# Will this change to a Trainium2 kernel pass its check?

The kernel runs 3 model parts in a row (electra, cnx2, lstm) on the 8 cores of one Trainium2 chip. It is written with Tile and Bass and kept as a source tree under src/, which a build step joins into one file. The check builds it, runs it in the instruction-level simulator with the race detector on, and compares the outputs with a reference. The source before the change passes.

## The change

~~~diff
--- a/src/common/columns.py
+++ b/src/common/columns.py
@@ -12,13 +12,6 @@
         self.spans[key] = (self.used, n)
         self.used += n
         assert self.used <= P
-    def add_side_by_side(self, key, *vectors):
-        at = 0
-        for v in vectors:
-            self.parts.append((self.rows[self.used : self.used + 1, at : at + v.shape[0]], v.unsqueeze(0)))
-            at += v.shape[0]
-        self.spans[key] = (self.used, 1)
-        self.used += 1
     def loads(self, queue):
         return [(queue, self.rows, self.parts)]
     def turn(self, psum):
--- a/src/electra/load.py
+++ b/src/electra/load.py
@@ -5,12 +5,12 @@
     ins = kit.ins
     weight = lambda name: ins[f"electra_w_{name}"].rearrange("(k p) n -> p k n", p=P)
     x = [("act" if i % 2 else "sp", kit.tile(f"x_sb{i}"), [(kit.tile(f"x_sb{i}")[:], ins["electra_x"][i * P : (i + 1) * P, :])]) for i in range(TILES)]
+    bias = ("act", kit.b_qk, [(kit.b_qk[:, i * HEAD : (i + 1) * HEAD], ins[f"electra_b_{name}"].unsqueeze(0)) for i, name in enumerate("qk")])
     qk = ("act", kit.w_qk, [(kit.w_qk[:, :, 0:HEAD], weight("q")), (kit.w_qk[:, :, HEAD:], weight("k"))])
     v = ("sp", kit.w_v, [(kit.w_v[:], weight("v"))])
-    return x + [qk, v, ("sp", kit.b_v, [(kit.b_v[:], ins["electra_b_v"].unsqueeze(0))])]
+    return [bias, qk] + x + [v, ("sp", kit.b_v, [(kit.b_v[:], ins["electra_b_v"].unsqueeze(0))])]
 def vectors(kit):
     cols = Columns(kit, "e")
-    cols.add_side_by_side("b_qk", kit.ins["electra_b_q"], kit.ins["electra_b_k"])
     cols.add("b_up", kit.ins["electra_b_up"])
     return cols
 def own_rows(kit):
--- a/src/electra/plan.py
+++ b/src/electra/plan.py
@@ -6,7 +6,7 @@
         Buffer("w_qk", [P, KD, 2 * HEAD], BF, "start", "qkv"),
         Buffer("w_v", [P, KD, HEAD], BF, "start", "qkv"),
         Buffer("b_v", [1, HEAD], BF, "start", "qkv"),
-        Buffer("e_rows", [P, P], BF, "start", "qkv"),
+        Buffer("e_rows", [P, P], BF, "start", "mix"),
         Buffer("e_cols", [P, P], F32, "start", "ffn"),
         Buffer("x_own", [OWN, DIM], BF, "start", "mix"),
         Buffer("e_w_o", [HEAD, 8, DIM], BF, "start", "mix"),
@@ -19,7 +19,7 @@
         Buffer("e_w_up", [P, KD, HID], BF, "start", "ffn"),
         Buffer("e_w_down", [P, KH, DIM], BF, "start", "ffn"),
         Buffer("xT", [P, KD, ROWS], BF, "qkv", "qkv"),
-        Buffer("b_q_scaled", [P, 1], F32, "qkv", "qkv"),
+        Buffer("b_qk", [1, P], BF, "start", "qkv"),
         Buffer("qT", [HEAD, ROWS], BF, "qkv", "attend"),
         Buffer("kT", [HEAD, ROWS], BF, "qkv", "attend"),
         Buffer("v", [P, TILES, HEAD], BF, "qkv", "attend"),
--- a/src/electra/qkv.py
+++ b/src/electra/qkv.py
@@ -1,5 +1,5 @@
 from src.common.order import side_by_side
-from src.common.kit import ACT, ALU, F32, P
+from src.common.kit import ACT, F32, P
 from src.common.turns import turn
 from src.electra.config import HEAD, KD, ROWS, SCALE, TILES
 def run(kit, psum):
@@ -8,14 +8,13 @@
         ps = turn(kit, psum, kit.tile(f"x_sb{i}")[:], KD)
         copy = nc.scalar.copy if i % 2 else nc.vector.tensor_copy
         copy(xT[:, :, i * P : (i + 1) * P], ps)
-    kit.e_col.turn(psum)
-    nc.vector.tensor_scalar(kit.b_q_scaled[:], kit.e_col("b_qk"), SCALE, None, ALU.mult)
     for lo, n in ((0, 512), (512, 128)):
         ps = psum.tile([P, 512], F32, name="qk_ps", tag="one")
+        nc.tensor.matmul(ps[:, 0:n], lhsT=kit.b_qk[:], rhs=kit.ones_row[:, 0:n], start=True, stop=False)
         for k in range(KD):
-            nc.tensor.matmul(ps[:, 0:n], lhsT=kit.w_qk[:, k, :], rhs=xT[:, k, lo : lo + n], start=k == 0, stop=k == KD - 1)
-        q = nc.scalar.activation(qT[:, lo : lo + n], ps[0:HEAD, 0:n], ACT.Identity, bias=kit.b_q_scaled[0:HEAD, :], scale=SCALE)
-        k = nc.vector.tensor_scalar(kT[:, lo : lo + n], ps[HEAD:P, 0:n], kit.e_col("b_qk", lo=HEAD), None, ALU.add)
+            nc.tensor.matmul(ps[:, 0:n], lhsT=kit.w_qk[:, k, :], rhs=xT[:, k, lo : lo + n], start=False, stop=k == KD - 1)
+        q = nc.scalar.activation(qT[:, lo : lo + n], ps[0:HEAD, 0:n], ACT.Copy, scale=SCALE)
+        k = nc.vector.tensor_copy(kT[:, lo : lo + n], ps[HEAD:P, 0:n])
         side_by_side(kit, k, q)
 def values(kit, psum):
     nc = kit.nc
--- a/src/schedule.py
+++ b/src/schedule.py
@@ -40,11 +40,9 @@
     psum.use(one=[0, 1, 2, 3, 4, 5, 6])
     warm.spin(kit, psum, 8)
     columns = [electra_load.vectors(kit), cnx2_load.vectors(kit), lstm_load.vectors(kit)]
-    stream.run(columns[0].loads("act"))
-    for early in (kit.w_qk[0:1, 0, 0:16], kit.e_rows[0:1, 0:16]):
-        stream.hold(early)
     everyones, own = lstm_load.small(kit)
-    stream.run(columns[1].loads("pool") + columns[2].loads("pool"))
+    for c in columns:
+        stream.run(c.loads("pool"))
     stream.run(electra_load.own_rows(kit) + electra_load.rest(kit) + cnx2_load.gains(kit) + everyones + lstm_load.back(kit, 0, 1))
     qkv.run(kit, psum)
     psum.use(two=[0, 2], mix=[4], turn=[6, 7])
@@ -53,7 +51,7 @@
     mix.send(kit, ex)
     stream.hold(kit.mix_out[0:1, 0, 0:16])
     stream.run(electra_load.last(kit) + cnx2_load.first(kit) + own + lstm_load.back(kit, 2, 3))
-    for c in columns[1:]:
+    for c in columns:
         c.turn(psum)
     taps.build(kit, 0, range(3))
     warm.spin(kit, psum, 6)
~~~

## Review

Nothing has been printed yet beyond the diff, which moves the q and k biases into a matmul and reorders loads. This read asks in which order src/schedule.py runs loads, holds, phases and column turns.

~~~text
$ cat -n src/schedule.py | sed -n '1,80p'
1	from concourse import bass, mybir
2	from src.common import consts, warm, zone
3	from src.common.arena import Arena
4	from src.common.exchange import Exchange
5	from src.common.kit import BF, Kit
6	from src.common.psum import Banks
7	from src.common.stream import Stream
8	from src.electra import attention, ffn, load as electra_load, mix, out as electra_out, plan as electra_plan, qkv
9	from src.cnx2 import down, enter, load as cnx2_load, out as cnx2_out, plan as cnx2_plan, taps, up
10	from src.cnx2.config import BLOCKS, HALO, HALVES, KD, MAIN, WINDOW
11	from src.cnx2.conv import Conv, send
12	from src.lstm import load as lstm_load, plan as lstm_plan, start, tables
13	from src.electra.config import HEAD, OWN
14	from src.lstm import gates
15	from src.lstm.chunks import CHUNKS, PIECES
16	from src.lstm.config import DIM, KIN, TRAIL
17	from src.lstm.pipeline import Pipeline
18	ENGINES = {getattr(mybir.EngineType, x) for x in ("PE", "Activation", "DVE", "Pool", "SP")}
19	def run(tc, ins, outs):
20	    kit = Kit(tc, ins, outs)
21	    ex = Exchange(kit, 48)
22	    with tc.tile_pool(name="arena", bufs=1) as pool, tc.tile_pool(name="work", bufs=2) as work, tc.tile_pool(name="banks", bufs=1, space=bass.MemoryType.PSUM) as banks:
23	        kit.sb = Arena(pool, consts.buffers() + electra_plan.buffers() + cnx2_plan.buffers() + lstm_plan.buffers())
24	        psum = Banks(banks)
25	        zone.lay_out(kit, heads=HEAD, own=OWN, blocks=KD * MAIN, width=KD * WINDOW, trail=TRAIL)
26	        ex.landing("zone", "size_in0", "size_in1", "y1T_in")
27	        ex.landing(*[f"part_in{i}" for i in range(len(CHUNKS) - 1)], *[f"{name}{c.q}" for c in CHUNKS for name in ("o_in", "hT_in")])
28	        ex.landing_in_dram("y0_d", [640, 512], BF)
29	        ex.landing_in_dram("y1_d", [384, 768], BF)
30	        for c in CHUNKS[:-2]:
31	            ex.landing_in_dram(f"y2_d{c.q}", [c.rows, DIM], BF)
32	        with ex.open(), tc.manual_schedule(engines=ENGINES):
33	            stream = Stream(kit)
34	            first_layer(kit, ex, work, psum, stream)
35	            second_layer(kit, ex, work, psum, stream)
36	            third_layer(kit, ex, work, psum, stream)
37	def first_layer(kit, ex, work, psum, stream):
38	    stream.run(electra_load.first(kit))
39	    consts.build(kit)
40	    psum.use(one=[0, 1, 2, 3, 4, 5, 6])
41	    warm.spin(kit, psum, 8)
42	    columns = [electra_load.vectors(kit), cnx2_load.vectors(kit), lstm_load.vectors(kit)]
43	    stream.run(columns[0].loads("act"))
44	    for early in (kit.w_qk[0:1, 0, 0:16], kit.e_rows[0:1, 0:16]):
45	        stream.hold(early)
46	    everyones, own = lstm_load.small(kit)
47	    stream.run(columns[1].loads("pool") + columns[2].loads("pool"))
48	    stream.run(electra_load.own_rows(kit) + electra_load.rest(kit) + cnx2_load.gains(kit) + everyones + lstm_load.back(kit, 0, 1))
49	    qkv.run(kit, psum)
50	    psum.use(two=[0, 2], mix=[4], turn=[6, 7])
51	    attention.run(kit, work, psum)
52	    psum.use(one=[0, 1, 2, 3, 4, 5, 6])
53	    mix.send(kit, ex)
54	    stream.hold(kit.mix_out[0:1, 0, 0:16])
55	    stream.run(electra_load.last(kit) + cnx2_load.first(kit) + own + lstm_load.back(kit, 2, 3))
56	    for c in columns[1:]:
57	        c.turn(psum)
58	    taps.build(kit, 0, range(3))
59	    warm.spin(kit, psum, 6)
60	    mix.run(kit, work, psum)
61	    ffn.up(kit, psum)
62	    taps.build(kit, 0, range(3, 6))
63	    ffn.down(kit, work, psum)
64	    stream.run(cnx2_load.rest(kit))
65	def second_layer(kit, ex, work, psum, stream):
66	    nc = kit.nc
67	    psum.use(one=[0, 1, 2], sum=[3, 6], two=[4], small=[6])
68	    enter.run(kit, psum)
69	    conv = Conv(kit, psum, 0)
70	    for half in HALVES:
71	        conv.run(half)
72	    for b in range(BLOCKS):
73	        send(kit, work, psum, ex, b, conv)
74	        stream.hold(kit.tile(f"h_out{b}")[0:1, 5, 0:16])
75	        if b == 0:
76	            stream.run(lstm_load.drive(kit, 0, 1, 2, 3))
77	        else:
78	            stream.run(lstm_load.projection(kit) + lstm_load.down(kit))
79	        if b == 0:
80	            enter.residual(kit, 0, kit.taken0, 0, WINDOW, masked=True)
~~~

The order is loads first, consts, warm, columns, holds, qkv, attention, mix.send, then turns of columns[1:]. This read asks how Stream queues loads and what a hold does on its queues.

~~~text
$ cat -n src/common/stream.py | sed -n '1,60p'
1	RING = 24
2	class Stream:
3	    def __init__(self, kit):
4	        self.kit, self.turn = kit, 0
5	        self.ring = [kit.tc.alloc_semaphore(f"stream{i}") for i in range(RING)]
6	    def load(self, queue, tile, parts):
7	        if queue == "pool":
8	            for dst, src in parts:
9	                self.kit.nc.gpsimd.dma_start(out=dst, in_=src)
10	            return
11	        tc, engine = self.kit.tc, {"sp": self.kit.nc.sync, "act": self.kit.nc.scalar}[queue]
12	        sem = self.ring[self.turn % RING]
13	        self.turn += 1
14	        with tc.tile_critical(name=f"load{self.turn}", done={(sem, 16 * len(parts)): [tile]}):
15	            for dst, src in parts:
16	                engine.dma_start(out=dst, in_=src).then_inc(sem, 16)
17	    def hold(self, sign):
18	        self.kit.nc.sync.dma_start(out=self.kit.held[:], in_=sign)
19	    def run(self, loads):
20	        for queue, tile, parts in loads:
21	            self.load(queue, tile, parts)
~~~

Each non-pool load takes one of 24 semaphores in turn, and a hold is a sync-queue DMA. This read asks how src/common/arena.py places buffers by their first and last phase, and whether phase names are ordered there.

~~~text
$ cat -n src/common/arena.py | sed -n '1,80p'
1	from concourse import mybir
2	STAGES = (
3	    "start", "qkv", "attend", "mix", "ffn", "enter", "conv0", "up0", "down0", "conv1", "up1", "down1", "leave", "drive", "steps", "tail",
4	)
5	ALIGN = 32
6	CAPACITY = 176 * 1024
7	class Buffer:
8	    def __init__(self, name, shape, dtype, born, dies):
9	        self.name, self.shape, self.dtype = name, list(shape), dtype
10	        self.born, self.dies = STAGES.index(born), STAGES.index(dies)
11	        size = mybir.dt.size(dtype)
12	        for d in shape[1:]:
13	            size *= d
14	        self.size, self.offset = -(-size // ALIGN) * ALIGN, None
15	def place(buffers):
16	    placed = []
17	    for b in buffers:
18	        at = 0
19	        for other in sorted(placed, key=lambda o: o.offset):
20	            together = other.born <= b.dies and b.born <= other.dies
21	            if together and at < other.offset + other.size and other.offset < at + b.size:
22	                at = other.offset + other.size
23	        b.offset = at
24	        placed.append(b)
25	    return max(b.offset + b.size for b in buffers)
26	def assign(buffers):
27	    life = lambda b: b.dies - b.born
28	    orders = (lambda b: -b.size, lambda b: -life(b) * b.size, lambda b: (-life(b), -b.size), lambda b: (b.born, -b.size), lambda b: (-b.dies, -b.size))
29	    keys = [lambda b, key=key: (life(b) < len(STAGES) - 1, key(b)) for key in orders]
30	    best = min(keys, key=lambda key: place(sorted(buffers, key=key)))
31	    top = place(sorted(buffers, key=best))
32	    need = max(sum(b.size for b in buffers if b.born <= s <= b.dies) for s in range(len(STAGES)))
33	    assert top <= CAPACITY, f"the arena needs {top} bytes a partition, {need} at the fullest stage"
34	    return top
35	class Arena:
36	    def __init__(self, pool, plans):
37	        self.pool, self.tiles = pool, {}
38	        self.plan = {b.name: b for b in plans}
39	        assert len(self.plan) == len(plans), "a name is planned twice"
40	        self.top = assign(plans)
41	    def __getitem__(self, name):
42	        if name not in self.tiles:
43	            b = self.plan[name]
44	            self.tiles[name] = self.pool.tile(b.shape, b.dtype, name=name, offset=b.offset)
45	        return self.tiles[name]
~~~

Arena packs by stage lifetimes against 176 KiB. This read asks which e_rows slices Columns writes, and what its turn reads and writes.

~~~text
$ cat -n src/common/columns.py | sed -n '1,50p'
1	from src.common.kit import BF, P
2	class Columns:
3	    def __init__(self, kit, name):
4	        self.kit, self.rows, self.cols = kit, kit.sb[f"{name}_rows"], kit.sb[f"{name}_cols"]
5	        kit.t[f"{name}_col"] = self
6	        kit.nc.vector.memset(self.rows[:], 0.0)
7	        self.used, self.spans, self.parts = 0, {}, []
8	    def add(self, key, vector):
9	        src = vector if len(vector.shape) == 2 else vector.rearrange("(n w) -> n w", w=P)
10	        n = src.shape[0]
11	        self.parts.append((self.rows[self.used : self.used + n, :], src))
12	        self.spans[key] = (self.used, n)
13	        self.used += n
14	        assert self.used <= P
15	    def add_side_by_side(self, key, *vectors):
16	        at = 0
17	        for v in vectors:
18	            self.parts.append((self.rows[self.used : self.used + 1, at : at + v.shape[0]], v.unsqueeze(0)))
19	            at += v.shape[0]
20	        self.spans[key] = (self.used, 1)
21	        self.used += 1
22	    def loads(self, queue):
23	        return [(queue, self.rows, self.parts)]
24	    def turn(self, psum):
25	        ps = psum.tile([P, 1024], BF, name="cols_ps", tag="one")
26	        self.kit.nc.tensor.transpose(ps[:, 0:P], self.rows[:], self.kit.ident[:])
27	        self.kit.nc.vector.tensor_copy(self.cols[:], ps[:, 0:P])
28	    def __call__(self, key, i=0, lo=0, hi=P):
29	        start, n = self.spans[key]
30	        return self.cols[lo:hi, start + i : start + i + 1]
31	    def span(self, key):
32	        start, n = self.spans[key]
33	        return self.cols[:, start : start + n]
~~~

e_rows is read by one transpose in turn. The Arena print showed that placement follows sizes and stages. This read asks which buffers src/electra/plan.py declares, with births, deaths and sizes.

~~~text
$ cat -n src/electra/plan.py | sed -n '1,60p'
1	from src.common.arena import Buffer
2	from src.common.kit import BF, F32, P
3	from src.electra.config import DIM, HEAD, HID, KD, KH, OWN, ROWS, SPREAD, TILES
4	def buffers():
5	    return [Buffer(f"x_sb{i}", [P, DIM], BF, "start", "qkv") for i in range(TILES)] + [
6	        Buffer("w_qk", [P, KD, 2 * HEAD], BF, "start", "qkv"),
7	        Buffer("w_v", [P, KD, HEAD], BF, "start", "qkv"),
8	        Buffer("b_v", [1, HEAD], BF, "start", "qkv"),
9	        Buffer("e_rows", [P, P], BF, "start", "qkv"),
10	        Buffer("e_cols", [P, P], F32, "start", "ffn"),
11	        Buffer("x_own", [OWN, DIM], BF, "start", "mix"),
12	        Buffer("e_w_o", [HEAD, 8, DIM], BF, "start", "mix"),
13	        Buffer("e_b_o", [1, DIM], BF, "start", "mix"),
14	        Buffer("e_b_down", [1, DIM], BF, "start", "ffn"),
15	        Buffer("e_g_a", [SPREAD, DIM], BF, "start", "mix"),
16	        Buffer("e_b_a", [SPREAD, DIM], BF, "start", "mix"),
17	        Buffer("e_g_m", [SPREAD, DIM], BF, "start", "ffn"),
18	        Buffer("e_b_m", [SPREAD, DIM], BF, "start", "ffn"),
19	        Buffer("e_w_up", [P, KD, HID], BF, "start", "ffn"),
20	        Buffer("e_w_down", [P, KH, DIM], BF, "start", "ffn"),
21	        Buffer("xT", [P, KD, ROWS], BF, "qkv", "qkv"),
22	        Buffer("b_q_scaled", [P, 1], F32, "qkv", "qkv"),
23	        Buffer("qT", [HEAD, ROWS], BF, "qkv", "attend"),
24	        Buffer("kT", [HEAD, ROWS], BF, "qkv", "attend"),
25	        Buffer("v", [P, TILES, HEAD], BF, "qkv", "attend"),
26	        Buffer("pT", [P, TILES, ROWS], BF, "attend", "attend"),
27	        Buffer("mix_out", [HEAD, 8, OWN], BF, "attend", "mix"),
28	        Buffer("x1", [OWN, DIM], BF, "mix", "ffn"),
29	        Buffer("x1T", [P, KD, OWN], BF, "ffn", "ffn"),
30	        Buffer("e_hid", [P, KH, OWN], BF, "ffn", "ffn"),
31	        Buffer("y0", [OWN, DIM], BF, "ffn", "tail"),
32	    ]
~~~

Arena placement depends on each Buffer in all plans; e_rows now lives to mix. This grep asks what constants set each size in src/.

~~~text
$ grep -rnE '^[A-Z][A-Za-z_, 0-9]* = ' src
src/electra/config.py:1:ROWS, DIM, HID, HEAD = 640, 512, 2048, 64
src/electra/config.py:2:TILES = ROWS // 128
src/electra/config.py:3:KD = DIM // 128
src/electra/config.py:4:KH = HID // 128
src/electra/config.py:5:FIRST = 256
src/electra/config.py:6:MAIN, HALO, EXTRA = 48, 3, 32
src/electra/config.py:7:WINDOW = MAIN + 2 * HALO
src/electra/config.py:8:OWN = WINDOW + EXTRA
src/electra/config.py:9:SPREAD = 96
src/electra/config.py:10:SCALE = 0.125
src/electra/config.py:11:EPS = 1e-5
src/cnx2/config.py:1:ROWS, DIM, HID = 384, 768, 384
src/cnx2/config.py:2:ALL_HID = 3072
src/cnx2/config.py:3:BLOCKS = 2
src/cnx2/config.py:4:KD, KH = DIM // 128, HID // 128
src/cnx2/config.py:5:MAIN, HALO, TAPS = 48, 3, 7
src/cnx2/config.py:6:WINDOW = MAIN + 2 * HALO
src/cnx2/config.py:7:EPS = 1e-6
src/cnx2/config.py:8:HALVES = (slice(0, 3), slice(3, 6))
src/cnx2/config.py:9:WIDTHS = (WINDOW, MAIN)
src/schedule.py:18:ENGINES = {getattr(mybir.EngineType, x) for x in ("PE", "Activation", "DVE", "Pool", "SP")}
src/common/kit.py:2:BF, F32 = mybir.dt.bfloat16, mybir.dt.float32
src/common/kit.py:3:ACT = mybir.ActivationFunctionType
src/common/kit.py:4:ALU = mybir.AluOpType
src/common/kit.py:5:AX = mybir.AxisListType
src/common/kit.py:6:CORES = 8
src/common/kit.py:7:P = 128
src/common/kit.py:8:STORE = 1024
src/common/arena.py:2:STAGES = (
src/common/arena.py:5:ALIGN = 32
src/common/arena.py:6:CAPACITY = 176 * 1024
src/common/stream.py:1:RING = 24
src/common/psum.py:2:BANK = 2048
src/common/psum.py:3:IDLE = 7
src/common/exchange.py:3:GROUP = [list(range(CORES))]
src/common/shards.py:1:CORES = ("core_a", "core_b", "hbm")
src/lstm/gates.py:3:TAGS = ("gates_a", "gates_b")
src/lstm/step.py:4:LOW, HIGH = slice(0, GROUP), slice(GROUP, P)
src/lstm/config.py:1:STEPS, BATCH, DIM, HID = 12, 32, 1536, 384
src/lstm/config.py:2:CELLS, GROUPS, GROUP = 192, 3, 64
(60 lines in all)
~~~

This read asks which LSTM buffers, sizes and stages weigh in the arena from start to mix, against 180224 bytes.

~~~text
$ cat -n src/lstm/plan.py | sed -n '1,60p'
1	from src.common.arena import Buffer
2	from src.common.kit import BF, F32, P
3	from src.lstm.chunks import CHUNKS, PIECES
4	from src.lstm.config import BATCH, CELLS, DIM, GATES, HID, K, KH, STEPS, TRAIL, WIDE
5	def buffers():
6	    out = [
7	        Buffer("l_rows", [P, P], BF, "start", "mix"),
8	        Buffer("l_cols", [P, P], F32, "start", "tail"),
9	        Buffer("w_back", [P, K, GATES], BF, "start", "steps"),
10	        Buffer("w_in", [P, K, GATES], BF, "start", "steps"),
11	        Buffer("b_in", [1, GATES], BF, "start", "steps"),
12	        Buffer("h0", [BATCH, DIM], BF, "start", "drive"),
13	        Buffer("c0", [BATCH, CELLS], BF, "start", "drive"),
14	        Buffer("h0T", [P, K, BATCH], BF, "start", "steps"),
15	        Buffer("cell", [P, WIDE], F32, "start", "steps"),
16	        Buffer("zone", [P, STEPS * TRAIL], BF, "start", "tail"),
17	        Buffer("l_w_o", [P, K, CELLS], BF, "enter", "tail"),
18	        Buffer("l_b_o", [1, CELLS], BF, "start", "tail"),
19	        Buffer("w_mup", [P, K, HID], BF, "enter", "tail"),
20	        Buffer("w_mdown", [P, KH, DIM], BF, "enter", "tail"),
21	        Buffer("norm8", [8, 3, CELLS], BF, "start", "tail"),
22	    ]
23	    for n in PIECES:
24	        out += [
25	            Buffer(f"pick{n}", [8, 8 * n], BF, "conv1", "tail"),
26	            Buffer(f"vectors{n}", [8 * n, 2, CELLS], BF, "conv1", "tail"),
27	            Buffer(f"spread{n}", [8 * n, 15 * n], BF, "conv1", "tail"),
28	            Buffer(f"mean{n}", [8 * n, 8 * n], F32, "conv1", "tail"),
29	        ]
30	    out += [Buffer(f"part_in{i}", [P, DIM], BF, "start", "tail") for i in range(len(CHUNKS) - 1)]
31	    for c in CHUNKS:
32	        q = c.q
33	        out += [
34	            Buffer(f"x_cols{q}", [P, CELLS], BF, "drive", "tail"),
35	            Buffer(f"rest{q}", [P, CELLS], F32, "steps", "tail"),
36	            Buffer(f"o_out{q}", [P, CELLS], F32, "steps", "tail"),
37	            Buffer(f"normed{q}", [c.rows, CELLS], BF, "steps", "tail"),
38	            Buffer(f"o_in{q}", [c.rows, CELLS], F32, "start", "tail"),
39	            Buffer(f"y2_{q}", [c.rows, CELLS], BF, "steps", "tail"),
40	            Buffer(f"hT_out{q}", [P, K, c.piece], BF, "steps", "tail"),
41	            Buffer(f"hT_in{q}", [P, 8, K, c.piece], BF, "start", "tail"),
42	            Buffer(f"m_hid{q}", [P, KH, c.rows], BF, "steps", "tail"),
43	            Buffer(f"part_out{q}", [P, DIM], BF, "steps", "tail"),
44	        ]
45	    return out
~~~

This read asks which buffers src/cnx2/plan.py declares and which live from start to mix.

~~~text
$ cat -n src/cnx2/plan.py | sed -n '1,40p'
1	from src.common.arena import Buffer
2	from src.common.kit import BF, F32, P
3	from src.cnx2.config import BLOCKS, DIM, HID, KD, KH, MAIN, ROWS, TAPS, WIDTHS, WINDOW
4	def buffers():
5	    out = [
6	        Buffer("c_rows", [P, P], BF, "start", "mix"),
7	        Buffer("c_cols", [P, P], F32, "start", "leave"),
8	        Buffer("edge", [P, WINDOW], F32, "start", "conv0"),
9	        Buffer("u0", [P, 4, WINDOW], BF, "enter", "conv0"),
10	        Buffer("x1_full", [P, KD, WINDOW], F32, "down0", "conv1"),
11	        Buffer("y1", [MAIN, DIM], BF, "leave", "tail"),
12	        Buffer("y1T_in", [P, 8, KD, MAIN], BF, "start", "tail"),
13	        Buffer("plain", [P, KD, ROWS], F32, "up0", "down1"),
14	    ]
15	    for b in range(BLOCKS):
16	        w = WIDTHS[b]
17	        last = "leave" if b else "down1"
18	        out += [
19	            Buffer(f"c_g_a{b}", [MAIN, DIM], BF, "start", f"conv{b}"),
20	            Buffer(f"c_b_a{b}", [MAIN, DIM], BF, "start", f"conv{b}"),
21	            Buffer(f"c_w_up{b}", [P, KD, HID], BF, "enter" if b else "start", f"up{b}"),
22	            Buffer(f"c_w_down{b}", [P, KH, DIM], BF, "enter" if b else "start", f"down{b}"),
23	            Buffer(f"diag{b}", [P, KD, TAPS, P], BF, "conv0" if b else "start", f"conv{b}"),
24	            Buffer(f"bl{b}", [P, KD], F32, "enter", f"down{b}"),
25	            Buffer(f"xb{b}", [P, KD, w], F32, "enter" if b == 0 else "conv1", f"down{b}"),
26	            Buffer(f"h_out{b}", [P, KD, MAIN], BF, f"conv{b}", f"up{b}"),
27	            Buffer(f"hid{b}", [P, KH, ROWS], BF, f"up{b}", f"down{b}"),
28	            Buffer(f"scaled{b}", [P, KH, ROWS], BF, f"up{b}", f"down{b}"),
29	            Buffer(f"squares{b}", [P, KH], F32, f"up{b}", f"up{b}"),
30	            Buffer(f"size_out{b}", [1, 1], F32, f"up{b}", f"down{b}"),
31	            Buffer(f"size_in{b}", [1, 8, 1], F32, "start", "tail"),
32	            Buffer(f"y_out{b}", [P, 8, KD, w], BF, f"down{b}", last),
33	            Buffer(f"u{b + 1}", [P, KD, w], BF, f"down{b}", last),
34	        ]
35	    return out
~~~

src/common/consts.py was named in src/schedule.py. This read asks how ones_row, ident and held are set, on which engine, and what other buffers it declares.

~~~text
$ cat -n src/common/consts.py | sed -n '1,40p'
1	from concourse.masks import make_identity
2	from src.common.arena import Buffer
3	from src.common.kit import ACT, BF, F32, P
4	def buffers():
5	    return [
6	        Buffer("ident", [P, P], BF, "start", "tail"),
7	        Buffer("ones_row", [1, 512], BF, "start", "tail"),
8	        Buffer("ones_f", [P, P], F32, "start", "tail"),
9	        Buffer("minus_half", [P, 1], F32, "start", "tail"),
10	        Buffer("half", [P, 1], F32, "start", "tail"),
11	        Buffer("spare", [1, 1], F32, "start", "tail"),
12	        Buffer("held", [1, 16], BF, "start", "tail"),
13	        Buffer("zeros", [P, 512], BF, "start", "tail"),
14	    ]
15	def build(kit):
16	    nc = kit.nc
17	    make_identity(nc, kit.ident[:])
18	    for name, value in (("zeros", 0.0), ("ones_row", 1.0), ("ones_f", 1.0), ("minus_half", -0.5), ("half", 0.5)):
19	        nc.vector.memset(kit.tile(name)[:], value)
20	    nc.scalar.activation(kit.spare[:], kit.half[0:1, :], ACT.Exp)
~~~

Arena bytes must be summed. zone lives start to tail. This read asks the LSTM constants K, GATES, KH, WIDE and TRAIL.

~~~text
$ cat -n src/lstm/config.py | sed -n '1,20p'
1	STEPS, BATCH, DIM, HID = 12, 32, 1536, 384
2	CELLS, GROUPS, GROUP = 192, 3, 64
3	ORDER = (0, 2, 1)
4	GATES = 4 * CELLS
5	K = DIM // 128
6	KIN = 6
7	WIDE = GROUPS * BATCH
8	TRAIL = 544
9	FILL = 3
10	KH = HID // 128
11	THIRDS = 3
12	EPS = 1e-5
13	def state_column(k):
14	    return 32 + 64 * k if k < 8 else 64 + 128 * (k - 8)
15	def gate_columns(w, g, i):
16	    return w.rearrange("n (g m t) -> n g t m", g=2, t=GROUPS)[:, g, ORDER[i], :]
~~~

This read asks how many CHUNKS and PIECES exist and their rows and piece values, which size hT_in, o_in and part_in in the start stage.

~~~text
$ cat -n src/lstm/chunks.py | sed -n '1,40p'
1	from src.lstm.config import BATCH, DIM
2	class Chunk:
3	    def __init__(self, q, first, steps):
4	        self.q, self.first, self.steps = q, first, steps
5	        self.rows = steps * BATCH
6	        self.piece = self.rows // 8
7	        self.start = first * BATCH
8	    def parts(self, kit):
9	        if self is CHUNKS[-1]:
10	            return kit.hT_in1[0 : self.rows].rearrange("p r k i -> p (r k i)")[:, 0:DIM]
11	        return kit.tile(f"part_in{self.q}")[0 : self.rows, :]
12	    @property
13	    def narrow(self):
14	        return self.rows == BATCH
15	    def tile(self, kit, name):
16	        return kit.tile(f"{name}{self.q}")
17	CHUNKS = [Chunk(q, first, steps) for q, (first, steps) in enumerate(((0, 4), (4, 4), (8, 3), (11, 1)))]
18	PIECES = sorted({c.piece for c in CHUNKS})
~~~

With rows 128, 128, 96, 32, size-first packing gives 44224 permanent bytes plus likely 135008, under 180224; only e_rows, b_qk, c_rows, l_rows and edge likely move. This read asks whether src/electra/ffn.py holds a ring-one bank across later takes.

~~~text
$ cat -n src/electra/ffn.py | sed -n '1,30p'
1	from src.common.kit import ACT, ALU, F32, P
2	from src.common.norms import row_norm
3	from src.common.turns import turn
4	from src.electra.config import DIM, EPS, KD, KH, OWN
5	def up(kit, psum):
6	    nc = kit.nc
7	    nc.vector.tensor_copy(kit.x1T[:], turn(kit, psum, kit.x1[:], KD))
8	    for m in range(KH):
9	        ps = psum.tile([P, 512], F32, name="up_ps", tag="one")
10	        for k in range(KD):
11	            nc.tensor.matmul(ps[:, 0:OWN], lhsT=kit.e_w_up[:, k, m * P : (m + 1) * P], rhs=kit.x1T[:, k, :], start=k == 0, stop=k == KD - 1)
12	        nc.scalar.activation(kit.e_hid[:, m, :], ps[:, 0:OWN], ACT.Gelu_apprx_tanh, bias=kit.e_col("b_up", m), scale=1.0)
13	def down(kit, work, psum):
14	    nc = kit.nc
15	    ps = psum.tile([P, 512], F32, name="down_ps", tag="one")
16	    nc.tensor.matmul(ps[0:OWN, :], lhsT=kit.ones_row[:, 0:OWN], rhs=kit.e_b_down[:], start=True, stop=False)
17	    for m in range(KH):
18	        nc.tensor.matmul(ps[0:OWN, :], lhsT=kit.e_hid[:, m, :], rhs=kit.e_w_down[:, m, :], start=False, stop=m == KH - 1)
19	    v = work.tile([OWN, DIM], F32, name="residual")
20	    nc.vector.tensor_tensor(v[:], ps[0:OWN, :], kit.x1[:], ALU.add)
21	    row_norm(kit, work, kit.y0[:], v[:], kit.e_g_m[0:OWN, :], kit.e_b_m[0:OWN, :], EPS, DIM)
~~~

ffn.py takes, fills and empties each ring-one bank before reuse. Does the changed kernel pass?

## Verdict

1. The q and k biases become a one-row matmul; e_rows holds b_up alone, loads by GpSimd and turns after mix.send; two sync holds go.
2. Arena: START buffers plus qkv buffers were 178624 bytes; b_qk adds 256 and b_q_scaled leaves with 32, giving 178848 under 180224. Size-first packing by hand likely tops at 44224 + 135008 = 179232. There b_qk likely takes the old e_rows bytes, under pT; e_rows likely moves clear of live tiles. Landings live start to tail.
3. Semaphores: the first group gains one section and the column load loses one, so slots from the tenth on stay. The bias adds 2 x 16 = 32. The removed holds guarded no read: Tile's waits remain.
4. PSUM: the later turns shift by one. ffn.py finishes each bank before its ring reuse, and Tile adds the waits.
5. Order: the e_rows turn precedes ffn.py line 12, which reads e_cols; no cycle appears.
6. Values: (xW + b) x SCALE equals the former sum; ones_row is 512 wide.
7. The heaviest risk, arena capacity, comes out within the limit.

Forecast: passes.

## The check

~~~text
tile_stack_electra_cnx2_lstm.py: 46 modules, 1235 lines
Relative error of output 0 in the simulator: 3.222e-03
Relative error of output 1 in the simulator: 4.461e-03
Relative error of output 2 in the simulator: 5.397e-03
1 passed
~~~

## What the pass rests on

The check passed, with the relative errors of three outputs printed. Lines 34 to 64 of 02-tile.md lie around offset tiles: what does a write to a tile wait for when an earlier tile shares its bytes?

~~~text
$ cat -n docs/trainium-docs/programming-models/02-tile.md | sed -n '34,64p'
(library or docs, not printed)
~~~

Line 48 says of tiles placed with offset= that the first write of one waits for the last use of those that were written before it on the same bytes. Line 62 names one case in which the compile stops with a deadlock: one instruction whose input and output are two different tiles on the same bytes. With e_rows again ending at qkv, its 256 bytes likely fall inside pT. Does the build still find an order for the column turn that now follows attention?

The e_rows entry in src/electra/plan.py now ends at mix, which keeps its bytes away from pT of the attend stage. If it ends at qkv, size-first packing likely puts e_rows inside pT. The first write of pT in evacuated then waits for the last use of e_rows, the PE transpose in Columns.turn. PE is among the engines given to manual_schedule at src/schedule.py line 32, so it issues in written order there, and that transpose stands behind the mixed matmuls, which read pT. That is a cycle of waits, so Tile's scheduler should stop the build with a deadlock before any core runs.

~~~diff
--- a/src/electra/plan.py
+++ b/src/electra/plan.py
@@ -6,7 +6,7 @@
         Buffer("w_qk", [P, KD, 2 * HEAD], BF, "start", "qkv"),
         Buffer("w_v", [P, KD, HEAD], BF, "start", "qkv"),
         Buffer("b_v", [1, HEAD], BF, "start", "qkv"),
-        Buffer("e_rows", [P, P], BF, "start", "mix"),
+        Buffer("e_rows", [P, P], BF, "start", "qkv"),
         Buffer("e_cols", [P, P], F32, "start", "ffn"),
         Buffer("x_own", [OWN, DIM], BF, "start", "mix"),
         Buffer("e_w_o", [HEAD, 8, DIM], BF, "start", "mix"),
~~~

Deadlock at the build: the scheduler likely reports that a write of pT waits for the slot of e_rows, whose last reader on PE stands behind matmuls that read pT; the 8 cores never run.

~~~text
tile_stack_electra_cnx2_lstm.py: 46 modules, 1235 lines
E   concourse.bass_interp.DeadlockException: Deadlock detected!
E   Tile pT_439 (needed by I-440, InstTensorCopy from src/electra/attention.py:28) is waiting for a slot of tag 'offset=132800 bytes=6400 bufs=1 align_bytes=32' of pool 'arena' (bufs=1); live tiles on the bytes of that tag's free slots: e_rows_196.
E   If tiles on the same bytes must be live at the same time, give one of them other bytes, for example with offset= or a larger ring window.
Core 0 deadlocked waiting for tile slot pT_439 (space=SB, bytes=819200, tag=Some("offset=132800 bytes=6400 bufs=1 align_bytes=32_arena_95")) in I-440
Core 0 deadlocked waiting for tile slot pT_439 (space=SB, bytes=819200, tag=Some("offset=132800 bytes=6400 bufs=1 align_bytes=32_arena_95")) in I-464
(cores stuck: [0]; every core's waits and its program are in check.log)
1 failed
~~~

## Why

The change moves the e_rows transpose from src/electra/qkv.py to src/schedule.py, behind attention and mix.send. It extends e_rows from qkv to mix in src/electra/plan.py, so src/common/arena.py cannot place it on bytes of pT, whose stage is attend. That version passed. With that entry back at qkv, Tile's scheduler stopped the build: the pT write at src/electra/attention.py line 28 waited for a slot on whose bytes e_rows was still live, its transpose being written after attention. The runs isolate this lifetime, but not the removed holds, the bias matmul or the shifted PSUM banks.

In the source before the change and in the version that passed, e_rows was planned to end no earlier than the stage of its transpose; in the build that failed it ended before.

Read before the verdict: src/schedule.py:1-80, src/common/stream.py:1-60, src/common/arena.py:1-80, src/common/columns.py:1-50, src/electra/plan.py:1-60, src/lstm/plan.py:1-60, src/cnx2/plan.py:1-40, src/common/consts.py:1-40, src/lstm/config.py:1-20, src/lstm/chunks.py:1-40, src/electra/ffn.py:1-30.
